# Will this change to a Trainium2 kernel pass its check?

The kernel runs 3 model parts in a row (gptneo, difft, gpt2xl) on the 8 cores of one Trainium2 chip. It is written with Tile and Bass and kept as a source tree under src/, which a build step joins into one file. The check builds it, runs it in the instruction-level simulator with the race detector on, and compares the outputs with a reference. The source before the change passes.

## The change

~~~diff
--- a/src/gptneo/config.py
+++ b/src/gptneo/config.py
@@ -21,7 +21,7 @@
     "g.v": (5 * HEADS * E * 2, "g.qkv.a", "g.att.b"),
     "g.xT": (KD * 80 * 4, "load", "g.mid.b"),
     "g.own": (D * 2, "load", "load"),
-    **_per_chunk("x", lambda c: len(CHUNKS[c]) * D * 2, "g.ln.{c}", "g.ln.{c}"),
+    **_per_chunk("x", lambda c: len(CHUNKS[c]) * D * 2, "load", "g.ln.{c}"),
     **_per_chunk("xn", lambda c: len(CHUNKS[c]) * D * 2, "g.ln.{c}", "g.ln.{c}"),
     **_per_chunk("hT", lambda c: KD * tokens(c) * 2, "g.ln.{c}", "g.qkv.{c}"),
     **_per_chunk("qT", lambda c: HEADS * tokens(c) * 2, "g.qkv.{c}", "g.att.{c}"),
--- a/src/gptneo/load.py
+++ b/src/gptneo/load.py
@@ -1,14 +1,20 @@
 from src.common.types import BF16, F32
 from src.common.transpose import turn
 from src.common.vectors import Columns
-from src.gptneo.config import D, E, HEADS, HID, KD, KF
+from src.gptneo.config import CHUNKS, D, E, HEADS, HID, KD, KF
+def tokens(ctx, c):
+    x = ctx.arena.new(f"g.x.{c}", [128, len(CHUNKS[c]), D], BF16)
+    for n, g in enumerate(CHUNKS[c]):
+        ctx.nc.sync.dma_start(out=x[:, n, :], in_=ctx.ins["gptneo_x"][g * 128 : (g + 1) * 128, :])
 def weights(ctx):
     nc, ins, arena = ctx.nc, ctx.ins, ctx.arena
-    for n in ("q", "k", "v"):
+    tokens(ctx, "a")
+    for n in ("k", "q", "v"):
         w = arena.new(f"g.w{n}", [128, KD, HEADS * E], BF16)
         src = ins[f"gptneo_w_{n}"].rearrange("(k p) e -> p k e", p=128)
         for k in range(0, KD, 8):
             nc.sync.dma_start(out=w[:, k : k + 8, :], in_=src[:, k : k + 8, :])
+    tokens(ctx, "b")
     w = arena.new("g.wo", [128, HEADS, D], BF16)
     nc.sync.dma_start(out=w[:], in_=ins["gptneo_w_o"].rearrange("(h e) d -> e h d", h=HEADS))
     w = arena.new("g.wup", [128, KD, HID], BF16)
--- a/src/gptneo/qkv.py
+++ b/src/gptneo/qkv.py
@@ -7,10 +7,9 @@
 def layer_norm(ctx, c):
     nc = ctx.nc
     hT = ctx.arena.new(f"g.hT.{c}", [128, KD, tokens(c)], BF16)
-    xs, xns = (ctx.arena.new(f"g.{name}.{c}", [128, len(CHUNKS[c]), D], BF16) for name in ("x", "xn"))
-    for n, g in enumerate(CHUNKS[c]):
+    xs, xns = ctx.arena[f"g.x.{c}"], ctx.arena.new(f"g.xn.{c}", [128, len(CHUNKS[c]), D], BF16)
+    for n in range(len(CHUNKS[c])):
         x, xn = xs[:, n, :], xns[:, n, :]
-        nc.sync.dma_start(out=x, in_=ctx.ins["gptneo_x"][g * 128 : (g + 1) * 128, :])
         stats, mv, var = ctx.tiny("bn", 24), ctx.tiny("mv", 2), ctx.tiny("ln_var")
         for j in range(4):
             nc.vector.bn_stats(out=stats[:, 6 * j : 6 * j + 6], in_=x[:, 512 * j : 512 * j + 512])
--- a/src/schedule.py
+++ b/src/schedule.py
@@ -4,31 +4,57 @@
 from src.gptneo import attn as g_attn, ffn as g_ffn, finish as g_finish, load as g_load, oproj as g_oproj, qkv as g_qkv
 def start(ctx):
     consts.make(ctx)
+    g_load.weights(ctx)
     g_load.columns(ctx)
-    g_load.weights(ctx)
     g_load.own_tokens(ctx)
     d_load.small(ctx)
     x_load.small(ctx)
 STEPS = [
     ("load", start),
-    ("g.ln.a", lambda c: g_qkv.layer_norm(c, "a")), ("g.qkv.a", lambda c: g_qkv.qkv(c, "a")), ("g.att.a", lambda c: g_attn.attention(c, "a")),
+    ("g.ln.a", lambda c: g_qkv.layer_norm(c, "a")),
+    ("g.qkv.a", lambda c: g_qkv.qkv(c, "a")),
+    ("g.att.a", lambda c: g_attn.attention(c, "a")),
     ("g.o.a", lambda c: g_oproj.project(c, "a")),
-    ("g.ln.b", lambda c: g_qkv.layer_norm(c, "b")), ("g.qkv.b", lambda c: g_qkv.qkv(c, "b")),
+    ("g.ln.b", lambda c: g_qkv.layer_norm(c, "b")),
+    ("g.qkv.b", lambda c: g_qkv.qkv(c, "b")),
     ("d.load1", d_load.weights1),
-    ("g.att.b", lambda c: g_attn.attention(c, "b")), ("g.o.b", lambda c: g_oproj.project(c, "b")),
-    ("g.mid.a", lambda c: g_oproj.middle(c, "a")), ("g.up.a", lambda c: g_ffn.up(c, "a")), ("g.dn.a", lambda c: g_ffn.down(c, "a")),
-    ("g.mid.b", lambda c: g_oproj.middle(c, "b")), ("g.fin.a", lambda c: g_finish.finish(c, "a")), ("g.up.b", lambda c: g_ffn.up(c, "b")),
+    ("g.att.b", lambda c: g_attn.attention(c, "b")),
+    ("g.o.b", lambda c: g_oproj.project(c, "b")),
+    ("g.mid.a", lambda c: g_oproj.middle(c, "a")),
+    ("g.up.a", lambda c: g_ffn.up(c, "a")),
+    ("g.dn.a", lambda c: g_ffn.down(c, "a")),
+    ("g.mid.b", lambda c: g_oproj.middle(c, "b")),
+    ("g.fin.a", lambda c: g_finish.finish(c, "a")),
+    ("g.up.b", lambda c: g_ffn.up(c, "b")),
     ("d.load2", d_load.weights2),
-    ("d.qkv.a", lambda c: d_qkv.qkv(c, "a")), ("d.att.a", lambda c: d_attn.attention(c, "a")), ("d.o.a", lambda c: d_oproj.project(c, "a")),
-    ("g.dn.b", lambda c: g_ffn.down(c, "b")), ("x.keys", x_load.keys),
-    ("d.mid.a", lambda c: d_oproj.middle(c, "a")), ("d.up.a", lambda c: d_ffn.up(c, "a")), ("d.dn.a", lambda c: d_ffn.down(c, "a")),
+    ("d.qkv.a", lambda c: d_qkv.qkv(c, "a")),
+    ("d.att.a", lambda c: d_attn.attention(c, "a")),
+    ("d.o.a", lambda c: d_oproj.project(c, "a")),
+    ("g.dn.b", lambda c: g_ffn.down(c, "b")),
+    ("x.keys", x_load.keys),
+    ("d.mid.a", lambda c: d_oproj.middle(c, "a")),
+    ("d.up.a", lambda c: d_ffn.up(c, "a")),
+    ("d.dn.a", lambda c: d_ffn.down(c, "a")),
     ("g.fin.b", lambda c: g_finish.finish(c, "b")),
-    ("x.load1", x_load.weights1), ("d.qkv.b", lambda c: d_qkv.qkv(c, "b")), ("x.vals", x_load.values), ("d.fin.a", lambda c: (d_finish.finish(c, "a"), x_qkv.send_rows(c))),
-    ("d.att.b", lambda c: d_attn.attention(c, "b")), ("d.o.b", lambda c: d_oproj.project(c, "b")),
-    ("x.in", x_qkv.read_rows), ("x.qkv", x_qkv.qkv), ("x.load2", x_load.weights2), ("x.att", x_attn.attention), ("x.o", x_oproj.project),
-    ("d.mid.b", lambda c: d_oproj.middle(c, "b")), ("d.up.b", lambda c: d_ffn.up(c, "b")), ("x.mid", x_oproj.middle),
-    ("d.dn.b", lambda c: d_ffn.down(c, "b")), ("x.up", x_ffn.up), ("x.dn", x_ffn.down),
-    ("d.fin.b", lambda c: d_finish.finish(c, "b")), ("x.out", x_ffn.finish),
+    ("x.load1", x_load.weights1),
+    ("d.qkv.b", lambda c: d_qkv.qkv(c, "b")),
+    ("x.vals", x_load.values),
+    ("d.fin.a", lambda c: (d_finish.finish(c, "a"), x_qkv.send_rows(c))),
+    ("d.att.b", lambda c: d_attn.attention(c, "b")),
+    ("d.o.b", lambda c: d_oproj.project(c, "b")),
+    ("x.in", x_qkv.read_rows),
+    ("x.qkv", x_qkv.qkv),
+    ("x.load2", x_load.weights2),
+    ("x.att", x_attn.attention),
+    ("x.o", x_oproj.project),
+    ("d.mid.b", lambda c: d_oproj.middle(c, "b")),
+    ("d.up.b", lambda c: d_ffn.up(c, "b")),
+    ("x.mid", x_oproj.middle),
+    ("d.dn.b", lambda c: d_ffn.down(c, "b")),
+    ("x.up", x_ffn.up),
+    ("x.dn", x_ffn.down),
+    ("d.fin.b", lambda c: d_finish.finish(c, "b")),
+    ("x.out", x_ffn.finish),
 ]
 ORDER = [name for name, _ in STEPS]
 def run(ctx):
~~~

## Review

The diff moves the lifetime start of the x tiles in src/gptneo/config.py from g.ln.{c} to load, so their placement in memory may change. Which other tiles does that table list, with which sizes and first and last steps, and which of them meet the new x intervals?

~~~text
$ cat -n src/gptneo/config.py | sed -n '1,60p'
1	T, D, HEADS, E, HID = 640, 2048, 2, 128, 1024
2	KD, KF = D // 128, HID // 128
3	EPS, SCALE = 1e-5, 0.0884
4	CHUNKS = {"a": (0, 1), "b": (2, 3, 4)}
5	OWN = 16
6	def tokens(c):
7	    return 128 * len(CHUNKS[c])
8	def slots(c):
9	    return OWN * len(CHUNKS[c])
10	def _per_chunk(name, size, first, last):
11	    return {f"g.{name}.{c}": (size(c), first.format(c=c), last.format(c=c)) for c in CHUNKS}
12	BUFFERS = {
13	    "g.wq": (KD * HEADS * E * 2, "load", "g.qkv.b"),
14	    "g.wk": (KD * HEADS * E * 2, "load", "g.qkv.b"),
15	    "g.wv": (KD * HEADS * E * 2, "load", "g.qkv.b"),
16	    "g.wo": (HEADS * D * 2, "load", "g.o.b"),
17	    "g.wup": (KD * HID * 2, "load", "g.up.b"),
18	    "g.wdn": (KF * D * 2, "load", "g.dn.b"),
19	    "g.cols": (104 * 4, "load", "g.fin.b"),
20	    "g.kT": (HEADS * T * 2, "g.qkv.a", "g.att.b"),
21	    "g.v": (5 * HEADS * E * 2, "g.qkv.a", "g.att.b"),
22	    "g.xT": (KD * 80 * 4, "load", "g.mid.b"),
23	    "g.own": (D * 2, "load", "load"),
24	    **_per_chunk("x", lambda c: len(CHUNKS[c]) * D * 2, "g.ln.{c}", "g.ln.{c}"),
25	    **_per_chunk("xn", lambda c: len(CHUNKS[c]) * D * 2, "g.ln.{c}", "g.ln.{c}"),
26	    **_per_chunk("hT", lambda c: KD * tokens(c) * 2, "g.ln.{c}", "g.qkv.{c}"),
27	    **_per_chunk("qT", lambda c: HEADS * tokens(c) * 2, "g.qkv.{c}", "g.att.{c}"),
28	    **_per_chunk("mixT", lambda c: HEADS * tokens(c) * 2, "g.att.{c}", "g.o.{c}"),
29	    **_per_chunk("so", lambda c: KD * tokens(c) * 2, "g.o.{c}", "g.o.{c}"),
30	    **_per_chunk("ro", lambda c: KD * tokens(c) * 2, "g.o.{c}", "g.mid.{c}"),
31	    **_per_chunk("x1", lambda c: KD * slots(c) * 4, "g.mid.{c}", "g.fin.{c}"),
32	    **_per_chunk("hs", lambda c: KD * slots(c) * 2, "g.mid.{c}", "g.mid.{c}"),
33	    **_per_chunk("hag", lambda c: KD * tokens(c) * 2, "g.mid.{c}", "g.up.{c}"),
34	    **_per_chunk("hid", lambda c: KF * tokens(c) * 2, "g.up.{c}", "g.dn.{c}"),
35	    **_per_chunk("sd", lambda c: KD * tokens(c) * 2, "g.dn.{c}", "g.dn.{c}"),
36	    **_per_chunk("rd", lambda c: KD * tokens(c) * 2, "g.dn.{c}", "g.fin.{c}"),
37	    **_per_chunk("y", lambda c: KD * slots(c) * 2, "g.fin.{c}", "d.mid.{c}"),
38	    **_per_chunk("nat", lambda c: D * 2, "g.fin.{c}", "g.fin.{c}"),
39	}
40	_ALL = ("core_a", "core_b", "hbm")
41	SHARDS = {
42	    **{f"gptneo_w_{n}": (None, _ALL) for n in ("q", "k", "v", "up")},
43	    "gptneo_w_o": (_ALL, None),
44	    "gptneo_w_down": (_ALL, None),
45	    "gptneo_b_up": (_ALL,),
46	}
~~~

The table shows g.x.a at 2*2048*2 = 8192 bytes and g.x.b at 3*2048*2 = 12288 bytes, both now live from load; g.x.b must then survive steps g.ln.a to g.o.a. From the BUFFERS name and the ctx.arena calls of the diff: which lines of src/ consume BUFFERS and define the arena?

~~~text
$ grep -rnE 'BUFFERS|Arena|\bORDER\b|arena\.(end|close|free|step|begin|enter|at)|def plan|def place' src
src/main.py:12:    last = schedule.ORDER[-1]
src/main.py:13:    buffers = {**gptneo.BUFFERS, **difft.BUFFERS, **gpt2xl.BUFFERS, **{n: (size, "load", last) for n, size in consts.BUFFERS.items()}}
src/main.py:15:        ctx.open(stack, buffers, schedule.ORDER)
src/gptneo/config.py:12:BUFFERS = {
src/schedule.py:33:ORDER = [name for name, _ in STEPS]
src/common/ctx.py:2:from src.common.arena import Arena
src/common/ctx.py:14:        self.arena = Arena(stack.enter_context(tc.sbuf_pool(name="arena", bufs=1)), buffers, order)
src/common/arena.py:19:class Arena:
src/common/consts.py:17:BUFFERS = {"c.ident": 256, "c.causal": 256, "c.far": 256, "c.ones": 512, "c.ones16": 256}
src/difft/config.py:14:BUFFERS = {
src/build.py:181:    def place(name):
src/gpt2xl/config.py:7:BUFFERS = {
~~~

The consumers are src/main.py line 13 and src/common/ctx.py line 14, and class Arena begins at src/common/arena.py line 19. From there: how does the arena place tiles, does it check total size and overlap, and does it test that a tile is requested or fetched in its step?

~~~text
$ cat -n src/common/arena.py | sed -n '1,60p'
1	from src.common.types import size_of
2	LINE = 64
3	def pack(buffers, order):
4	    at = {s: n for n, s in enumerate(order)}
5	    placed, offsets = [], {}
6	    for name, (size, first, last) in sorted(buffers.items(), key=lambda b: (-b[1][0], b[0])):
7	        lo, hi = at[first], at[last]
8	        assert lo <= hi, name
9	        size = -(-size // LINE) * LINE
10	        taken = sorted((o, o + n) for o, n, a, b in placed if a <= hi and lo <= b)
11	        spot = 0
12	        for start, end in taken:
13	            if spot + size <= start:
14	                break
15	            spot = max(spot, end)
16	        placed.append((spot, size, lo, hi))
17	        offsets[name] = spot
18	    return offsets, max(o + n for o, n, _, _ in placed)
19	class Arena:
20	    def __init__(self, pool, buffers, order):
21	        self.pool, self.buffers, self.tiles = pool, buffers, {}
22	        self.offsets, self.used = pack(buffers, order)
23	    def new(self, name, shape, dtype):
24	        free = size_of(dtype)
25	        for n in shape[1:]:
26	            free *= n
27	        assert free <= self.buffers[name][0], (name, free, self.buffers[name])
28	        assert name not in self.tiles, name
29	        self.tiles[name] = self.pool.tile(list(shape), dtype, name=name.replace(".", "_"), offset=self.offsets[name])
30	        return self.tiles[name]
31	    def __getitem__(self, name):
32	        return self.tiles[name]
~~~

pack sorts by falling size and first-fits by inclusive step intervals, so listed lifetimes that meet never share bytes, but lines 3-32 hold no cap on the used total and no check of the step at access. From src/main.py line 13: what other tables enter, and what is done with the used total?

~~~text
$ cat -n src/main.py | sed -n '1,40p'
1	from contextlib import ExitStack
2	from src import schedule
3	from src.common import consts
4	from src.common.ctx import Ctx
5	from src.difft import config as difft
6	from src.gpt2xl import config as gpt2xl
7	from src.gptneo import config as gptneo
8	def input_shard_spec():
9	    return {**gptneo.SHARDS, **difft.SHARDS, **gpt2xl.SHARDS}
10	def tile_stack_gptneo_difft_gpt2xl_kernel(tc, ins, outs):
11	    ctx = Ctx(tc, ins, outs)
12	    last = schedule.ORDER[-1]
13	    buffers = {**gptneo.BUFFERS, **difft.BUFFERS, **gpt2xl.BUFFERS, **{n: (size, "load", last) for n, size in consts.BUFFERS.items()}}
14	    with ExitStack() as stack:
15	        ctx.open(stack, buffers, schedule.ORDER)
16	        schedule.run(ctx)
~~~

The arena lines show that each tile takes an explicit offset from pack, whose result depends on every table. The grep pointed to src/difft/config.py line 14: which sizes and intervals does that BUFFERS table hold, and which of them are live at load beside the moved x tiles?

~~~text
$ cat -n src/difft/config.py | sed -n '1,60p'
1	T, D, HID, E, VE = 512, 1536, 512, 96, 192
2	KD, KF = D // 128, HID // 128
3	EPS, SCALE, OUT_SCALE, LAM0 = 1e-5, 0.102062073, 0.4, 0.6
4	CHUNKS = {"a": (0,), "b": (1, 2, 3)}
5	OWN = 16
6	def tokens(c):
7	    return 128 * len(CHUNKS[c])
8	def slots(c):
9	    return OWN * len(CHUNKS[c])
10	def first_slot(c):
11	    return OWN if c == "a" else 0
12	def _per_chunk(name, size, first, last):
13	    return {f"d.{name}.{c}": (size(c), first.format(c=c), last.format(c=c)) for c in CHUNKS}
14	BUFFERS = {
15	    "d.wqkv": (KD * 576 * 2, "d.load1", "d.qkv.b"),
16	    "d.wo": (2 * D * 2, "d.load1", "d.o.b"),
17	    "d.wgu": (KD * 2 * HID * 2, "d.load2", "d.up.b"),
18	    "d.wdn": (KF * D * 2, "d.load2", "d.dn.b"),
19	    "d.cols": (24 * 4, "load", "d.mid.b"),
20	    "d.trig": (4 * 2 * 48 * 2, "load", "d.qkv.b"),
21	    "d.gh": (VE * 4, "load", "d.att.b"),
22	    "d.cut": (4, "load", "d.att.b"),
23	    "d.kT": (2 * T * 2, "d.qkv.a", "d.att.b"),
24	    "d.v": (4 * VE * 2, "d.qkv.a", "d.att.b"),
25	    **_per_chunk("h0s", lambda c: KD * slots(c) * 2, "g.fin.{c}", "g.fin.{c}"),
26	    **_per_chunk("h0", lambda c: KD * tokens(c) * 2, "g.fin.{c}", "d.qkv.{c}"),
27	    **_per_chunk("h0n", lambda c: KD * tokens(c) * 2, "d.qkv.{c}", "d.qkv.{c}"),
28	    **_per_chunk("qT", lambda c: 2 * tokens(c) * 2, "d.qkv.{c}", "d.att.{c}"),
29	    **_per_chunk("mixT", lambda c: 2 * tokens(c) * 2, "d.att.{c}", "d.o.{c}"),
30	    **_per_chunk("so", lambda c: KD * tokens(c) * 2, "d.o.{c}", "d.o.{c}"),
31	    **_per_chunk("ro", lambda c: KD * tokens(c) * 2, "d.o.{c}", "d.mid.{c}"),
32	    **_per_chunk("x1", lambda c: KD * slots(c) * 4, "d.mid.{c}", "d.fin.{c}"),
33	    **_per_chunk("hs", lambda c: KD * slots(c) * 2, "d.mid.{c}", "d.mid.{c}"),
34	    **_per_chunk("hag", lambda c: KD * tokens(c) * 2, "d.mid.{c}", "d.up.{c}"),
35	    **_per_chunk("hid", lambda c: KF * tokens(c) * 2, "d.up.{c}", "d.dn.{c}"),
36	    **_per_chunk("sd", lambda c: KD * tokens(c) * 2, "d.dn.{c}", "d.dn.{c}"),
37	    **_per_chunk("rd", lambda c: KD * tokens(c) * 2, "d.dn.{c}", "d.fin.{c}"),
38	    **_per_chunk("y", lambda c: KD * slots(c) * 2, "d.fin.{c}", "x.out"),
39	    **_per_chunk("nat", lambda c: D * 2, "d.fin.{c}", "d.fin.{c}"),
40	}
41	_ALL = ("core_a", "core_b", "hbm")
42	SHARDS = {
43	    **{f"difft_w_{n}": (None, _ALL) for n in ("q", "k", "v", "mgate", "mup")},
44	    "difft_w_o": (_ALL, None),
45	    "difft_w_mdown": (_ALL, None),
46	}
~~~

src/main.py lines 10-16 pass the merged tables to ctx.open without a test of the total, and src/difft/config.py lines 14-40 give its intervals; placement still lacks gpt2xl. From the diff hunk on src/gptneo/qkv.py: which engines read g.x and write g.xn, and in what order does qkv use q, k and v?

~~~text
$ cat -n src/gptneo/qkv.py | sed -n '1,60p'
1	from src.common.evac import evac
2	from src.common.matmul import tokens_still, weights_still
3	from src.common.rsqrt import rsqrt
4	from src.common.transpose import turn
5	from src.common.types import ALU, BF16
6	from src.gptneo.config import CHUNKS, D, E, EPS, HEADS, KD, SCALE, T, tokens
7	def layer_norm(ctx, c):
8	    nc = ctx.nc
9	    hT = ctx.arena.new(f"g.hT.{c}", [128, KD, tokens(c)], BF16)
10	    xs, xns = (ctx.arena.new(f"g.{name}.{c}", [128, len(CHUNKS[c]), D], BF16) for name in ("x", "xn"))
11	    for n, g in enumerate(CHUNKS[c]):
12	        x, xn = xs[:, n, :], xns[:, n, :]
13	        nc.sync.dma_start(out=x, in_=ctx.ins["gptneo_x"][g * 128 : (g + 1) * 128, :])
14	        stats, mv, var = ctx.tiny("bn", 24), ctx.tiny("mv", 2), ctx.tiny("ln_var")
15	        for j in range(4):
16	            nc.vector.bn_stats(out=stats[:, 6 * j : 6 * j + 6], in_=x[:, 512 * j : 512 * j + 512])
17	        nc.vector.bn_aggr(out=mv[:], in_=stats[:].rearrange("p (j s) -> p j s", j=4))
18	        nc.vector.tensor_scalar_add(out=var[:], in0=mv[:, 1:2], scalar1=EPS)
19	        nc.vector.tensor_scalar(out=xn, in0=x, scalar1=mv[:, 0:1], scalar2=rsqrt(ctx, var[:]), op0=ALU.subtract, op1=ALU.mult)
20	        for k in range(0, KD, 8):
21	            bank = turn(ctx, [xn[:, (k + j) * 128 : (k + j + 1) * 128] for j in range(8)], 128, 128)
22	            for j in range(8):
23	                evac(ctx, hT[:, k + j, n * 128 : (n + 1) * 128], bank[:, j, :], scale=ctx.g("g_a", k + j), bias=ctx.g("b_a", k + j))
24	def qkv(ctx, c):
25	    a, n = ctx.arena, tokens(c)
26	    t0, hT = CHUNKS[c][0] * 128, a[f"g.hT.{c}"]
27	    if c == "a":
28	        a.new("g.kT", [128, HEADS, T], BF16)
29	        a.new("g.v", [128, 5, HEADS * E], BF16)
30	    qT = a.new(f"g.qT.{c}", [128, HEADS, n], BF16)
31	    def heads(w, done):
32	        weights_still(ctx, [(h, 128) for h in range(HEADS)], range(KD), lambda k, h: a[w][:, k, h * E : (h + 1) * E], lambda k: hT[:, k, :], n, done)
33	    heads("g.wk", lambda h, bank: evac(ctx, a["g.kT"][:, h, t0 : t0 + n], bank))
34	    heads("g.wq", lambda h, bank: evac(ctx, qT[:, h, :], bank, scale=SCALE))
35	    for j, g in enumerate(CHUNKS[c]):
36	        tokens_still(ctx, lambda k: hT[:, k, j * 128 : (j + 1) * 128], 128, range(KD), [(0, HEADS * E)], lambda k, _: a["g.wv"][:, k, :],
37	                     lambda _, bank: evac(ctx, a["g.v"][:, g, :], bank))
~~~

src/gptneo/qkv.py lines 16-19 read g.x on the vector engine, line 23 uses the columns g_a and b_a, and lines 33-37 use k, q, then v. The diff also moves columns behind weights: does src/gptneo/load.py make weights need a tile or table that columns sets, and what stands on the sync queue?

~~~text
$ cat -n src/gptneo/load.py | sed -n '1,60p'
1	from src.common.types import BF16, F32
2	from src.common.transpose import turn
3	from src.common.vectors import Columns
4	from src.gptneo.config import D, E, HEADS, HID, KD, KF
5	def weights(ctx):
6	    nc, ins, arena = ctx.nc, ctx.ins, ctx.arena
7	    for n in ("q", "k", "v"):
8	        w = arena.new(f"g.w{n}", [128, KD, HEADS * E], BF16)
9	        src = ins[f"gptneo_w_{n}"].rearrange("(k p) e -> p k e", p=128)
10	        for k in range(0, KD, 8):
11	            nc.sync.dma_start(out=w[:, k : k + 8, :], in_=src[:, k : k + 8, :])
12	    w = arena.new("g.wo", [128, HEADS, D], BF16)
13	    nc.sync.dma_start(out=w[:], in_=ins["gptneo_w_o"].rearrange("(h e) d -> e h d", h=HEADS))
14	    w = arena.new("g.wup", [128, KD, HID], BF16)
15	    src = ins["gptneo_w_up"].rearrange("(k p) f -> p k f", p=128)
16	    for k in range(0, KD, 4):
17	        nc.sync.dma_start(out=w[:, k : k + 4, :], in_=src[:, k : k + 4, :])
18	    w = arena.new("g.wdn", [128, KF, D], BF16)
19	    src = ins["gptneo_w_down"].rearrange("(k p) d -> p k d", p=128)
20	    for k in range(0, KF, 2):
21	        nc.sync.dma_start(out=w[:, k : k + 2, :], in_=src[:, k : k + 2, :])
22	def columns(ctx):
23	    ins = ctx.ins
24	    ctx.g = Columns(ctx, "g.cols", [(n, ins[f"gptneo_{n}"]) for n in ("g_a", "b_a", "b_o", "g_m", "b_m", "b_down", "b_up")])
25	def own_tokens(ctx):
26	    nc = ctx.nc
27	    x = ctx.ins["gptneo_x"].rearrange("(g r i) d -> g r i d", g=5, r=8)
28	    own = ctx.arena.new("g.own", [80, D], BF16)
29	    for g in range(5):
30	        nc.scalar.dma_start(out=own[g * 16 : g * 16 + 16, :], in_=x[g, ctx.mine(1, 1), :, :].rearrange("r i d -> (r i) d"))
31	    xT = ctx.arena.new("g.xT", [128, KD, 80], F32)
32	    for k in range(0, KD, 8):
33	        bank = turn(ctx, [own[:, (k + j) * 128 : (k + j + 1) * 128] for j in range(8)], 80, 128)
34	        b_o = ctx.g("b_o")[:, k : k + 8].unsqueeze(2).broadcast_to([128, 8, 80])
35	        nc.vector.tensor_add(out=xT[:, k : k + 8, :], in0=bank, in1=b_o)
~~~

Lines 5-24 of src/gptneo/load.py show sync carrying all the weights and weights reading nothing that columns sets. Hazards: total bytes, a reader past its interval, a queue blocked at load, a clash of the new name tokens when files are joined. In src/common: which pools, queues and tiles serve Columns, ctx and the arena?

~~~text
$ grep -rnE 'pool\(|\.tile\(|dma_start|class Columns|def __init__|def turn|def tiny|def open|\.used|arena\.new|self\.arena|nc\.tensor\.transpose|def make|def __call__' src/common
src/common/transpose.py:1:def turn(ctx, blocks, rows, cols):
src/common/transpose.py:5:        ctx.nc.tensor.transpose(view[:, b, :], block, ctx.arena["c.ident"][0:rows, 0:rows])
src/common/norm.py:19:    v = ctx.small.tile([128, n], F32, name="var", tag="var")
src/common/norm.py:27:        mean = ctx.small.tile([128, n], F32, name="mean", tag="mean")
src/common/norm.py:29:        c = ctx.sums.tile([128, k, n], F32, name="centred", tag="centred")
src/common/norm.py:32:    sq = ctx.sums.tile([128, k, n], F32, name="squares", tag="squares")
src/common/ctx.py:5:    def __init__(self, tc, ins, outs):
src/common/ctx.py:9:    def open(self, stack, buffers, order):
src/common/ctx.py:11:        self.small = stack.enter_context(tc.sbuf_pool(name="small", bufs=4))
src/common/ctx.py:12:        self.work = stack.enter_context(tc.sbuf_pool(name="work", bufs=2))
src/common/ctx.py:13:        self.sums = stack.enter_context(tc.sbuf_pool(name="sums", bufs=1))
src/common/ctx.py:14:        self.arena = Arena(stack.enter_context(tc.sbuf_pool(name="arena", bufs=1)), buffers, order)
src/common/ctx.py:16:            "mm": stack.enter_context(tc.psum_pool(name="ps_mm", bufs=3)),
src/common/ctx.py:17:            "tp": stack.enter_context(tc.psum_pool(name="ps_tp", bufs=2)),
src/common/ctx.py:18:            "at": stack.enter_context(tc.psum_pool(name="ps_at", bufs=2)),
src/common/ctx.py:19:            "st": stack.enter_context(tc.psum_pool(name="ps_st", bufs=1)),
src/common/ctx.py:22:        return self.psum[kind].tile([128, 512], F32, name=f"bank_{kind}", tag=kind)
src/common/ctx.py:24:        return self.psum["tp"].tile([128, 1024], BF16, name="bank_tp", tag="tp")
src/common/ctx.py:25:    def tiny(self, name, cols=1):
src/common/ctx.py:26:        return self.small.tile([128, cols], F32, name=name, tag=name)
src/common/reduce.py:3:    out = ctx.sums.tile([128, words], F32, name="slot_sum", tag="slot_sum")
src/common/output.py:14:        nc.scalar.dma_start(out=out[g * 128 : (g + 1) * 128, :].rearrange("(r i) d -> r i d", r=8), in_=recv[:, j * own : (j + 1) * own, :])
src/common/arena.py:20:    def __init__(self, pool, buffers, order):
src/common/arena.py:22:        self.offsets, self.used = pack(buffers, order)
src/common/arena.py:29:        self.tiles[name] = self.pool.tile(list(shape), dtype, name=name.replace(".", "_"), offset=self.offsets[name])
src/common/consts.py:2:def make(ctx):
src/common/vectors.py:2:class Columns:
src/common/vectors.py:3:    def __init__(self, ctx, name, vectors):
src/common/vectors.py:7:        stage = ctx.work.tile([128, 128], BF16, name="vec_stage", tag="vec_stage")
src/common/vectors.py:13:                nc.scalar.dma_start(out=stage[row : row + full, :], in_=v[0 : full * 128].rearrange("(r c) -> r c", c=128))
src/common/vectors.py:15:                nc.scalar.dma_start(out=stage[row + full : row + full + 1, 0:rest], in_=v[full * 128 : full * 128 + rest].rearrange("(r c) -> r c", r=1))
src/common/vectors.py:19:        nc.tensor.transpose(bank[:, 0:rows], stage[0:rows, :], ctx.arena["c.ident"][0:rows, 0:rows])
src/common/vectors.py:20:        self.tile = ctx.arena.new(name, [128, rows], F32)
src/common/vectors.py:22:    def __call__(self, key, k=None):
src/common/softmax.py:6:    e = ctx.work.tile([128, width], BF16, name=name, tag=name)
src/common/rsqrt.py:6:    y = ctx.small.tile([128, n], F32, name=name, tag=name)[0:p, :]
src/common/rsqrt.py:7:    t = ctx.small.tile([128, n], F32, name=name + "_t", tag=name + "_t")[0:p, :]
~~~

The pools stand in src/common/ctx.py lines 11-19, and src/common/vectors.py lines 13-15 load columns on the scalar queue, apart from the sync weights. Placement still lacks the third table that src/main.py line 13 merges, src/gpt2xl/config.py: which sizes and intervals does it add, so that the total can be worked out?

~~~text
$ cat -n src/gpt2xl/config.py | sed -n '1,50p'
1	B, D, E, PAST, HID, QKV = 48, 1600, 64, 128, 800, 256
2	KD, KF = -(-D // 128), -(-HID // 128)
3	EPS, SCALE = 1e-5, 0.125
4	KEYS, PITCH = PAST + 1, PAST + 2
5	GROUP, ZPITCH = 16, 16 * 34
6	STAGE = 8
7	BUFFERS = {
8	    "x.wqkv": (KD * 3 * QKV * 2, "x.load1", "x.qkv"),
9	    "x.wo": (2 * D * 2, "x.load1", "x.o"),
10	    "x.wup": (KD * HID * 2, "x.load2", "x.up"),
11	    "x.wdn": (KF * D * 2, "x.load2", "x.dn"),
12	    "x.cols": (91 * 4, "load", "x.out"),
13	    "x.mask": (4, "load", "x.att"),
14	    "x.kT": (2 * B * PITCH * 2, "x.keys", "x.att"),
15	    "x.raw": (2 * STAGE * 256 * 2, "x.keys", "x.keys"),
16	    "x.v": (B * 256 * 2, "x.vals", "x.att"),
17	    "x.qz": (6 * ZPITCH * 2, "x.keys", "x.att"),
18	    "x.x3s": (12 * 8 * 2, "d.fin.a", "x.in"),
19	    "x.x3g": (8 * 12 * 8 * 2, "d.fin.a", "x.in"),
20	    "x.x3": (KD * B * 4, "x.in", "x.mid"),
21	    "x.h": (KD * B * 2, "x.in", "x.qkv"),
22	    "x.qT": (2 * B * 4, "x.qkv", "x.att"),
23	    "x.vT": (2 * B * 4, "x.qkv", "x.att"),
24	    "x.mixT": (2 * B * 2, "x.att", "x.o"),
25	    "x.so": (KD * B * 2, "x.o", "x.o"),
26	    "x.ro": (8 * KD * B * 2, "x.o", "x.mid"),
27	    "x.x1": (KD * B * 4, "x.mid", "x.out"),
28	    "x.h2": (KD * B * 2, "x.mid", "x.up"),
29	    "x.hid": (KF * B * 2, "x.up", "x.dn"),
30	    "x.sd": (KD * B * 2, "x.dn", "x.dn"),
31	    "x.rd": (8 * KD * B * 2, "x.dn", "x.out"),
32	    "x.y": (KD * B * 2, "x.out", "x.out"),
33	    "x.rows": (D * 2, "x.out", "x.out"),
34	}
35	_ALL = ("core_a", "core_b", "hbm")
36	SHARDS = {"gpt2xl_w_up": (None, _ALL), "gpt2xl_b_up": (_ALL,), "gpt2xl_w_down": (_ALL, None)}
~~~

Packing all three tables by src/common/arena.py leaves g.x.b at 77824 to 90112 beside g.hT.b (65536) and moves g.x.a to 90112, g.xn.a to 98304, below g.wk (112128); later, larger tiles stay put. The new load.tokens repeats the name config.tokens: does src/build.py keep module names apart on joining?

~~~text
$ cat -n src/build.py | sed -n '120,199p'
120	            body = n.body if isinstance(n.body, list) else [n.body]
121	            mine = bound(body) | {x.arg for x in args}
122	            mine -= {g for x in ast.walk(n) if isinstance(x, ast.Global) for g in x.names}
123	            inner = [s for s in scopes if not isinstance(s, frozenset)] + [mine]
124	            for x in body:
125	                self.visit(x, inner, False)
126	        elif isinstance(n, ast.ClassDef):
127	            for x in (*n.bases, *n.keywords, *n.decorator_list):
128	                self.visit(x, scopes, top)
129	            for x in n.body:
130	                self.visit(x, [*scopes, frozenset(bound(n.body))], top)
131	        elif isinstance(n, COMPS):
132	            self.visit(n.generators[0].iter, scopes, top)
133	            mine = {x.id for g in n.generators for x in ast.walk(g.target) if isinstance(x, ast.Name)}
134	            inner = [s for s in scopes if not isinstance(s, frozenset)] + [mine]
135	            for x in ast.iter_child_nodes(n):
136	                if x is n.generators[0]:
137	                    for y in (x.target, *x.ifs):
138	                        self.visit(y, inner, top)
139	                else:
140	                    self.visit(x, inner, top)
141	        else:
142	            for x in ast.iter_child_nodes(n):
143	                self.visit(x, scopes, top)
144	
145	    def joined(self):
146	        lines = [x.encode() for x in self.text.rstrip("\n").split("\n")]
147	        for line, col, old, new in sorted(set(self.edits), reverse=True):
148	            end = old if isinstance(old, int) else col + len(old.encode())
149	            lines[line - 1] = lines[line - 1][:col] + new.encode() + lines[line - 1][end:]
150	        for n in self.drop:
151	            lines[n.lineno - 1 : n.end_lineno] = [b""] * (n.end_lineno - n.lineno + 1)
152	        return [x.decode() for x in lines]
153	
154	
155	LOADED = {}
156	
157	
158	def load(name):
159	    if name not in LOADED:
160	        if not path_of(name).exists():
161	            sys.exit(f"no such module: {name}")
162	        LOADED[name] = Module(name)
163	        for m in LOADED[name].imports:
164	            load(m)
165	    return LOADED[name]
166	
167	
168	def main():
169	    load("src.main")
170	    for m in LOADED.values():
171	        for n in m.tree.body:
172	            if n not in m.drop:
173	                m.visit(n, [], True)
174	
175	    def needs(a, b, seen):  # whether loading a needs b loaded first
176	        seen.add(a)
177	        return any(x == b or (x not in seen and needs(x, b, seen)) for x in LOADED[a].strong - {a})
178	
179	    order, begun = [], set()
180	
181	    def place(name):
182	        begun.add(name)
183	        m = LOADED[name]
184	        for x in (*m.imports, *sorted(m.strong)):
185	            if x not in begun and (x in m.strong or not any(needs(x, y, set()) for y in begun - set(order))):
186	                place(x)
187	        order.append(name)
188	
189	    for name in ["src.main", *LOADED]:
190	        if name not in begun:
191	            place(name)
192	    out, where = ['"""Built by src/build.py from the modules under src/: edit those."""', "from __future__ import annotations"], []
193	    for name in order:
194	        out.append(f"# ---- {name}")
195	        where.append((len(out), name.replace(".", "/") + ".py"))
196	        out += LOADED[name].joined()
197	    target = Path(sys.argv[1]) if len(sys.argv) > 1 else SRC.parent / f"tile_{NAME}.py"
198	    text = "\n".join(out) + "\n"
199	    compile(text, str(target), "exec")
~~~

Lines 120-139 visit names by scope and 145-152 rewrite them; the new load.tokens likely joins cleanly. Weightier: first-fit puts g.ro.a (from g.o.a) at 103936 to 112128, so the moved g.xn.a (98304 to 106496, formerly 81920 to 90112) now shares 2560 bytes with it. Who fills g.ro.a, and behind what wait?

~~~text
$ grep -rnE 'g\.(ro|so)\.|remote|barrier|semaphore|\bsem\b|sems|wait_ge|then_inc|peer|recv|def (swap|exchange|scatter|gather|send|all_)' src
src/gptneo/ffn.py:19:    recv = a.new(f"g.rd.{c}", [128, 8, KD * own], BF16)
src/gptneo/ffn.py:20:    exchange.scatter(ctx, recv[:], send[:].rearrange("p s d n -> p s (d n)"))
src/gptneo/oproj.py:10:    send = a.new(f"g.so.{c}", [128, 8, KD, g, OWN], BF16)
src/gptneo/oproj.py:15:    recv = a.new(f"g.ro.{c}", [128, 8, KD * slots(c)], BF16)
src/gptneo/oproj.py:16:    exchange.scatter(ctx, recv[:], send[:].rearrange("p s d g i -> p s (d g i)"))
src/gptneo/oproj.py:20:    total = sum_slots(ctx, a[f"g.ro.{c}"][:], KD * n)
src/common/reduce.py:2:def sum_slots(ctx, recv, words):
src/common/reduce.py:4:    ctx.nc.vector.tensor_reduce(out=out[:], in_=recv.rearrange("p r f -> p f r"), axis=AXIS.X, op=ALU.add)
src/common/output.py:10:    recv = nc.dram_tensor(f"rows_{which}_{tiles[0]}", [8, n, width], BF16)
src/common/output.py:11:    exchange.gather_dram(ctx, recv[:, :, :], rows[:])
src/common/output.py:14:        nc.scalar.dma_start(out=out[g * 128 : (g + 1) * 128, :].rearrange("(r i) d -> r i d", r=8), in_=recv[:, j * own : (j + 1) * own, :])
src/common/exchange.py:3:    with ctx.tc.collective(replica_groups=GROUPS, shared_outs=[out], sems=1, stream=stream) as cc:
src/common/exchange.py:4:        (arrived,) = cc.sems
src/common/exchange.py:5:        count = cc.remote_dma_broadcast_einops(out, in_, remote_sem=arrived, **pattern)
src/common/exchange.py:7:def scatter(ctx, recv, send, stream=None):
src/common/exchange.py:8:    _broadcast(ctx, recv, send, stream, rearrange="R p S f -> S p R f")
src/common/exchange.py:9:def gather(ctx, recv, send, stream=None):
src/common/exchange.py:10:    _broadcast(ctx, recv, send, stream, repeat="R p f -> S p R f")
src/common/exchange.py:11:def gather_dram(ctx, recv, send, stream=None):
src/common/exchange.py:12:    _broadcast(ctx, recv, send, stream, repeat="R p f -> S R p f")
src/difft/ffn.py:26:    recv = a.new(f"d.rd.{c}", [128, 8, KD * own], BF16)
src/difft/ffn.py:27:    exchange.scatter(ctx, recv[:], send[:].rearrange("p s d n -> p s (d n)"))
src/difft/oproj.py:15:    recv = a.new(f"d.ro.{c}", [128, 8, KD * slots(c)], BF16)
src/difft/oproj.py:16:    exchange.scatter(ctx, recv[:], send[:].rearrange("p s d g i -> p s (d g i)"))
src/gpt2xl/qkv.py:6:def send_rows(ctx):
src/gpt2xl/oproj.py:21:    recv = a.new(f"x.r{name}", [128, 8, KD * B], BF16)
src/gpt2xl/oproj.py:22:    exchange.gather(ctx, recv[:], send[:].rearrange("p d b -> p (d b)"))
~~~

src/gptneo/oproj.py lines 15-16 make g.ro a target of exchange.scatter, and src/common/exchange.py lines 3-5 let peers broadcast into it under tc.collective with shared_outs and one semaphore. Does the library make a sender wait until each receiving core has freed the old tile (g.xn.a) under shared_outs?

~~~text
$ grep -rnE 'shared_outs|entry.?barrier|ready.?to.?receive|core_barrier|collective_barrier' lib/concourse
(library or docs, not printed)
~~~

The rule for this scatter was not found: in lib/concourse/kernels/custom_comms/integration.py, lines 404-407 describe how the entry barrier of tc.collective is signalled and name no readers, and lines 4126-4127 say of the gathers through a DRAM ring (BiiDramRing) that the entry barrier of each is held behind the core's own readers of the slot being refilled. The code of shared_outs was not read, so that hazard stays weighed as open. What does the check return for the changed kernel?

## Verdict

1. The change loads g.x.a and g.x.b in step load, lengthens both lifetimes, puts columns after weights and loads k before q. 2. Memory: pack (src/common/arena.py 3-18) keeps meeting lifetimes apart. Worked over the three tables, g.x.b keeps 77824 to 90112; g.x.a moves to 90112 and g.xn.a to 98304. Both end below g.wk at 112128, so no growth of the total follows from them; the pool limit was not read. 3. Order: in src/gptneo/load.py weights uses nothing from columns, and Columns loads on the scalar queue (src/common/vectors.py 13-15). The vector reads of g.x (src/gptneo/qkv.py 16-19) likely receive Tile's waits on the earlier sync loads; that tracking was not read. 4. Names: src/build.py 120-152 renames by scope, so load.tokens likely does not clash with config.tokens. 5. The greatest risk: g.xn.a now ends at 106496 and g.ro.a starts at 103936, so peers' scatter (src/gptneo/oproj.py 15-16) lands on 2560 bytes that g.xn.a held, where before it held 81920 to 90112. A local wait alone would not hold a peer back. The scatter goes through tc.collective with shared_outs (src/common/exchange.py 3-5), and a docstring in the library's integration.py gives the entry barrier of gathers through a DRAM ring a wait for the core's readers of the slot being refilled. A like wait likely orders the reuse here, but the code itself stays unread: open, weighed as safe.

Forecast: passes.

## The check

~~~text
tile_stack_gptneo_difft_gpt2xl.py: 36 modules, 1022 lines
Relative error of output 0 in the simulator: 4.206e-03
Relative error of output 1 in the simulator: 5.974e-03
Relative error of output 2 in the simulator: 7.163e-03
1 passed
~~~

## What the pass rests on

The check passed with the largest relative error 7.163e-03; how the entry barrier treats g.ro.a over g.xn.a stays unread. The lifetime start "load" of the x rows looks like the choice that carries the change. How does lib/concourse/tile.py treat a tile placed by offset over one that is still read later?

~~~text
$ grep -rnE 'offset=|`offset`|offset: int|overlap|tile slot|released' lib/concourse/tile.py
(library or docs, not printed)
~~~

The hits in lib/concourse/tile.py, lines 78, 596, 751, 2147, 2149 and 2724, do not show tiles placed by offset. The method tile of a pool may be defined elsewhere in the library. Which file gives tile the offset parameter, and which text states what happens on overlap?

~~~text
$ grep -rnE 'offset: int \| None|offset: Optional|explicit offset|at .?offset.? .*(tile|pool)|pinned|waiting for tile slot|bad release|overlapping tile' lib/concourse
(library or docs, not printed)
~~~

The hits name lib/concourse/tile_rust.pyi line 128 as the offset parameter; the tile_autobufs.py hits show pinned critical sections, a different matter. The stub around line 128 should carry the text. What does it say of a tile whose bytes cover an earlier tile with reads still to come?

~~~text
$ cat -n lib/concourse/tile_rust.pyi | sed -n '95,174p'
(library or docs, not printed)
~~~

Lines 111-129 of tile_rust.pyi give only the signature, with offset as an optional integer, and no text on overlap. The pages in docs/ may state the rule. Which page describes an offset tile whose bytes meet those of an older tile, and what follows: a wait, a refusal or a bad read?

~~~text
$ grep -rnE 'offset=|offset.*(overlap|slot|tile)|tile slot|overlap.*(tile|release)' docs
(library or docs, not printed)
~~~

The hits point to docs/trainium-docs/programming-models/02-tile.md lines 48 to 65, which state that tiles with offsets may overlap and that Tile still adds waits for earlier users. What do those lines say of a read of the older tile that comes after the first write of the newer one?

~~~text
$ cat -n docs/trainium-docs/programming-models/02-tile.md | sed -n '44,68p'
(library or docs, not printed)
~~~

Lines 48 and 62 of 02-tile.md say of tiles placed by offset that the first write to a tile is held until the older tiles on those bytes are used for the last time, and that one instruction reading a tile while writing another over the same bytes ends the compile in a deadlock; these two lines do not name a cycle through several instructions. Restoring the old start in BUFFERS packs g.xn.a at 81920 to 90112, inside g.x.b at 77824 to 90112. Does the build then find a cycle?

The start "load" in the x row of BUFFERS keeps g.x.a and g.xn.a off the bytes of g.x.b, which is now written in step load. With the old start, pack puts g.x.a at 73728 to 81920 and g.xn.a at 81920 to 90112, both meeting g.x.b at 77824 to 90112. The load of g.x.b must wait for the last use of g.x.a in g.ln.a, that use writes g.xn.a, and g.xn.a must wait for the last use of g.x.b in g.ln.b. The waits form a cycle, so the kernel should deadlock at the build.

~~~diff
--- a/src/gptneo/config.py
+++ b/src/gptneo/config.py
@@ -21,7 +21,7 @@
     "g.v": (5 * HEADS * E * 2, "g.qkv.a", "g.att.b"),
     "g.xT": (KD * 80 * 4, "load", "g.mid.b"),
     "g.own": (D * 2, "load", "load"),
-    **_per_chunk("x", lambda c: len(CHUNKS[c]) * D * 2, "load", "g.ln.{c}"),
+    **_per_chunk("x", lambda c: len(CHUNKS[c]) * D * 2, "g.ln.{c}", "g.ln.{c}"),
     **_per_chunk("xn", lambda c: len(CHUNKS[c]) * D * 2, "g.ln.{c}", "g.ln.{c}"),
     **_per_chunk("hT", lambda c: KD * tokens(c) * 2, "g.ln.{c}", "g.qkv.{c}"),
     **_per_chunk("qT", lambda c: HEADS * tokens(c) * 2, "g.qkv.{c}", "g.att.{c}"),
~~~

deadlock: Tile's scheduler likely stops the build with a message on tile slots or releases, naming g_x_b, g_x_a or g_xn_a, before any of the 8 cores runs.

~~~text
tile_stack_gptneo_difft_gpt2xl.py: 36 modules, 1022 lines
E   concourse.bass_interp.DeadlockException: Deadlock detected!
E   Tile g_x_b_154 (needed by I-155, InstDMACopy from src/gptneo/load.py:8) is waiting for a slot of tag 'offset=77824 bytes=12288 bufs=1 align_bytes=32' of pool 'arena' (bufs=1); live tiles on the bytes of that tag's free slots: g_x_a_142.
E   Tile x_qz_2133 (needed by I-2134, InstMemset from src/gpt2xl/load.py:41) is waiting for a slot of tag 'offset=24960 bytes=6528 bufs=1 align_bytes=32' of pool 'arena' (bufs=1); live tiles on the bytes of that tag's free slots: g_wdn_165.
E   Tile x_x3_3021 (needed by I-3628, InstMemset from src/gpt2xl/oproj.py:31) is waiting for a slot of tag 'offset=153024 bytes=2496 bufs=1 align_bytes=32' of pool 'arena' (bufs=1); live tiles on the bytes of that tag's free slots: d_wo_935.
E   Tile d_wgu_1804 (needed by I-1805, InstDMACopy from src/difft/load.py:17) is waiting for a slot of tag 'offset=32768 bytes=24576 bufs=1 align_bytes=32' of pool 'arena' (bufs=1); live tiles on the bytes of that tag's free slots: g_wup_160.
E   Tile d_wdn_1809 (needed by I-1810, InstDMACopy from src/difft/load.py:19) is waiting for a slot of tag 'offset=125120 bytes=12288 bufs=1 align_bytes=32' of pool 'arena' (bufs=1); live tiles on the bytes of that tag's free slots: g_wo_158, g_wq_148, g_wv_151.
E   If tiles on the same bytes must be live at the same time, give one of them other bytes, for example with offset= or a larger ring window.
Core 0 deadlocked waiting for tile slot g_x_b_154 (space=SB, bytes=1572864, tag=Some("offset=77824 bytes=12288 bufs=1 align_bytes=32_arena_111")) in I-155
Core 0 deadlocked waiting for tile slot g_x_b_154 (space=SB, bytes=1572864, tag=Some("offset=77824 bytes=12288 bufs=1 align_bytes=32_arena_111")) in I-156
Core 0 deadlocked waiting for tile slot g_x_b_154 (space=SB, bytes=1572864, tag=Some("offset=77824 bytes=12288 bufs=1 align_bytes=32_arena_111")) in I-157
Core 0 deadlocked waiting for tile slot x_qz_2133 (space=SB, bytes=835584, tag=Some("offset=24960 bytes=6528 bufs=1 align_bytes=32_arena_111")) in I-2134
Core 0 deadlocked waiting for tile slot x_x3_3021 (space=SB, bytes=319488, tag=Some("offset=153024 bytes=2496 bufs=1 align_bytes=32_arena_111")) in I-3628
Core 0 deadlocked waiting for tile slot d_wgu_1804 (space=SB, bytes=3145728, tag=Some("offset=32768 bytes=24576 bufs=1 align_bytes=32_arena_111")) in I-1805
Core 0 deadlocked waiting for tile slot d_wgu_1804 (space=SB, bytes=3145728, tag=Some("offset=32768 bytes=24576 bufs=1 align_bytes=32_arena_111")) in I-1806
Core 0 deadlocked waiting for tile slot d_wgu_1804 (space=SB, bytes=3145728, tag=Some("offset=32768 bytes=24576 bufs=1 align_bytes=32_arena_111")) in I-1807
Core 0 deadlocked waiting for tile slot d_wgu_1804 (space=SB, bytes=3145728, tag=Some("offset=32768 bytes=24576 bufs=1 align_bytes=32_arena_111")) in I-1808
Core 0 deadlocked waiting for tile slot d_wdn_1809 (space=SB, bytes=1572864, tag=Some("offset=125120 bytes=12288 bufs=1 align_bytes=32_arena_111")) in I-1810
(cores stuck: [0]; every core's waits and its program are in check.log)
1 failed
~~~

## Why

In src/gptneo/config.py the change starts the intervals of g.x.a and g.x.b at "load", the step in which src/gptneo/load.py now fills both, so pack in src/common/arena.py keeps g.x.b off the bytes of g.x.a and g.xn.a. Restoring the old start alone stopped the build in Tile's scheduler: g_x_b, needed by the copy at src/gptneo/load.py:8, waited for bytes at offset 77824 on which g_x_a was live. The printed message does not name g.xn.a, so its part in the predicted cycle is not isolated. Nor do the runs isolate what orders the peers' writes into g.ro.a after the reads of g.xn.a. In these runs the kernel passed where the BUFFERS interval of each g.x tile began with the step that loads it, and deadlocked at the build where it began later.

Read before the verdict: src/gptneo/config.py:1-60, src/common/arena.py:1-60, src/main.py:1-40, src/difft/config.py:1-60, src/gptneo/qkv.py:1-60, src/gptneo/load.py:1-60, src/gpt2xl/config.py:1-50, src/build.py:120-199.
